# Will this change to a Trainium2 kernel pass its check?

The kernel runs 3 model parts in a row (fnetb, mingru, cerebras) on the 8 cores of one Trainium2 chip. It is written with Tile and Bass and kept as a source tree under src/, which a build step joins into one file. The check builds it, runs it in the instruction-level simulator with the race detector on, and compares the outputs with a reference. The source before the change passes.

## The change

~~~diff
--- a/src/cerebras/mix.py
+++ b/src/cerebras/mix.py
@@ -16,8 +16,7 @@
             for s in (2 * half, 2 * half + 1):
                 lhsT, rhs = mem["values"][:, q, 128 * s : 128 * s + 128], mem["weights_t"][:, s, 4 * q : 4 * q + 4]
                 ins = c.PE.matmul(out[:, 4 * q : 4 * q + 4], lhsT=lhsT, rhs=rhs, start=False, stop=q == 47 and s == 3, skip_group_check=True)
-    c.marks["mixed"] = c.pe, c.pe.by(ins)
-    wait(c.DVE, *c.pe.now)
+    wait(c.DVE, c.pe, c.pe.by(ins))
     v = c.dve.by(c.DVE.tensor_copy(mem["mix_t"][:], out[:, 0:192]))
     c.holds(c.pe, *c.names("new_v", "spread", "values", "weights_t"), out)
     c.holds(c.dve, mem["mix_t"], out)
@@ -27,6 +26,7 @@
     waits(c.POOL, [c.links.sent.now, c.links.lent.now])
     wait(c.POOL, *c.links.ends.now)
     wait(c.POOL, c.dve, mixed)
-    c.links.gather(c.links.mix, mem["all_mix"][:], mem["mix_t"][:], settle=False)
+    c.links.gather(c.links.mix, mem["all_mix"][:], mem["mix_t"][:], settle=False, read=c.links.mix_sent)
+    c.marks["mix sent"] = c.links.mix_sent.now
     c.holds(c.pool, mem["mix_t"], mem["all_mix"])
 
--- a/src/cerebras/out.py
+++ b/src/cerebras/out.py
@@ -23,10 +23,10 @@
     wait(c.DVE, c.pe, summed)
     c.DVE.tensor_copy(x[:, 0:96].bitcast(BF), out)
     v = c.dve.by(c.DVE.bn_stats(x[:, 96:102], out))
-    c.marks["summed"] = c.dve, v
     c.dve.by(c.DVE.tensor_copy(mem["x_own"][:], out))
     wait(c.POOL, c.dve, v)
-    c.links.gather(c.links.x, mem["all_x"][:], x[:])
+    c.links.gather(c.links.x, mem["all_x"][:], x[:], read=c.links.x_sent)
+    c.marks["x sent"] = c.links.x_sent.now
     c.holds(c.dve, x, mem["x_own"], c.bank[0])
     c.holds(c.pool, x, mem["all_x"])
 
--- a/src/common/exchange.py
+++ b/src/common/exchange.py
@@ -20,6 +20,7 @@
         self.sent, self.lent, self.cast, self.read = (tick(n) for n in ("sent", "lent", "cast", "read"))
         self.pair, self.shared = ([tick(f"{n}{e}") for e in range(4)] for n in ("pair", "shared"))
         self.ends, self.mix, self.x = (tick(n) for n in ("ends_in", "mix_in", "x_in"))
+        self.mix_sent, self.x_sent = tick("mix_sent"), tick("x_sent")
         self.shares = tick("shares_in")
         self.rows, self.stats, self.slices = (tick(n) for n in ("rows_in", "stats_in", "slices_in"))
         self.hello = tick("hello")
@@ -33,13 +34,13 @@
         arrived.arrives(16)
         read.arrives(16)
         return c.pool.by(c.POOL.nop())
-    def gather(self, arrived, theirs, mine, settle=True, pattern="R p f -> S p R f"):
-        c, G = self.core, self.core.POOL
-        G.remote_dma_broadcast_einops(theirs, mine, arrived.sem, self.cast.sem, repeat=pattern)
-        self.cast.arrives(G.remote_dma_broadcast_local_sem_inc)
+    def gather(self, arrived, theirs, mine, settle=True, pattern="R p f -> S p R f", read=None):
+        c, G, read = self.core, self.core.POOL, read or self.cast
+        G.remote_dma_broadcast_einops(theirs, mine, arrived.sem, read.sem, repeat=pattern)
+        read.arrives(G.remote_dma_broadcast_local_sem_inc)
         arrived.arrives(16)
         if settle:
-            wait(G, *self.cast.now)
+            wait(G, *read.now)
         c.pool.by(G.nop())
     def deal(self, arrived, theirs, mine):
         c, G = self.core, self.core.POOL
--- a/src/common/stream.py
+++ b/src/common/stream.py
@@ -1,12 +1,12 @@
 from src.common.arena import REGION
 from src.common.tick import Tick, wait, waits
 UNIT, UNITS, DEPTH = 1536, REGION["ring"][1] // 1536, 6
-RUN, SHORT = 1536, 512
+RUN = 1536
 PART = 2048
-def cut(out, source, most):
+def cut(out, source):
     shape = out.shape
     n, d = (1, shape[1]) if len(shape) == 2 else shape[1:]
-    run = most if 2 * d > most else None
+    run = RUN if 2 * d > RUN else None
     if len(shape) == 2:
         k = -(-2 * d // PART)
         return [(out[:, i * d // k : (i + 1) * d // k], source[:, i * d // k : (i + 1) * d // k], run) for i in range(k)]
@@ -22,7 +22,7 @@
     def __init__(self, core):
         self.core, self.ticks = core, [Tick(core.tc, f"load{i}") for i in range(DEPTH)]
         self.rows, self.loads, self.by_name, self.next, self.head, self.issued = [], [], {}, 0, 0, 0
-        self.flown, self.run = [], RUN
+        self.flown = []
         self.placed = {}
     def list(self, rows):
         for row in rows:
@@ -37,8 +37,6 @@
             self.rows.append(load)
             self.loads.append(load)
             self.by_name[name] = load
-    def cut_at(self, run):
-        self.run = run
     def pump(self):
         while self.next < len(self.rows) and self.write(self.rows[self.next]):
             self.next += 1
@@ -59,7 +57,7 @@
         return True
     def fly(self, out, source, tensor, free):
         c, raised = self.core, []
-        for to, piece, run in cut(out, source, self.run):
+        for to, piece, run in cut(out, source):
             tick = self.ticks[len(self.flown) % DEPTH]
             if len(self.flown) >= DEPTH:
                 wait(c.SP, *self.flown[-DEPTH])
--- a/src/plan.py
+++ b/src/plan.py
@@ -1,7 +1,6 @@
 from src.cerebras import config as cerebras_config
 from src.cerebras import plan as cerebras
 from src.common import columns, consts, shared
-from src.common.stream import RUN, SHORT
 from src.common.tick import wait
 from src.fnetb import config as fnetb_config
 from src.fnetb import plan as fnetb
@@ -27,6 +26,6 @@
     rows = [lambda: wait(core.SP, *core.table[2].now), *tables, *early_rows, *(row for pair in zip(first, small) for row in pair), *first[len(small) :]]
     rows += [*gates[1:], *keys(2, 4), *y, *o, *keys(4, 7), *gated[:2], *early(0, 2), *keys(7, 10), *gated[2:], *gated_down, *early(2, 8)]
     rows += [*keys(10, 16), *later(8, 10), *heads[:6], *later(10, 12), *heads[6:], *later(12, 16), *dense[:4]]
-    rows += [("mixed",), lambda: core.stream.cut_at(SHORT), *dense[4:7], ("summed",), *dense[7:9], lambda: core.stream.cut_at(RUN), *dense[9:]]
+    rows += [("mix sent",), *dense[4:5], ("x sent",), *dense[5:]]
     core.stream.list(rows)
 
~~~

## Review

The diff drops the marks "mixed" and "summed", adds "mix sent" and "x sent", and gives two gathers a private read tick. Starting from those names: which lines in src set, read or wait for marks, the cast tick, and the gather call?

~~~text
$ grep -rnE 'marks|"mixed"|"summed"|\.cast\b|gather\(|links\.(mix|x)\b|cut_at|SHORT' src
src/schedule.py:136:    wait(c.POOL, *c.links.cast.now)
src/common/core.py:23:        self.marks = {}
src/common/stream.py:4:RUN, SHORT = 1536, 512
src/common/stream.py:40:    def cut_at(self, run):
src/common/stream.py:53:            if row[0] in c.marks:
src/common/stream.py:54:                wait(c.SP, *c.marks[row[0]])
src/common/stream.py:55:            return row[0] in c.marks
src/common/exchange.py:20:        self.sent, self.lent, self.cast, self.read = (tick(n) for n in ("sent", "lent", "cast", "read"))
src/common/exchange.py:36:    def gather(self, arrived, theirs, mine, settle=True, pattern="R p f -> S p R f"):
src/common/exchange.py:38:        G.remote_dma_broadcast_einops(theirs, mine, arrived.sem, self.cast.sem, repeat=pattern)
src/common/exchange.py:39:        self.cast.arrives(G.remote_dma_broadcast_local_sem_inc)
src/common/exchange.py:42:            wait(G, *self.cast.now)
src/common/exchange.py:46:        G.remote_dma_broadcast_einops(theirs, mine, arrived.sem, self.cast.sem, rearrange="R p (S f) -> S p R f")
src/common/exchange.py:47:        self.cast.arrives(G.remote_dma_broadcast_local_sem_inc)
src/common/exchange.py:49:        wait(G, *self.cast.now)
src/fnetb/tokens.py:14:    c, out, v, ready = core, core.mem["mixed"], core.pe.n, []
src/fnetb/plan.py:5:    "angles": ("values", 14336, (128, 8, 512), BF), "x_rows": ("values", LATER, (128, 768), BF), "mixed": ("values", LATER + 3072, (128, 3, 512), BF),
src/fnetb/columns.py:8:        terms.append((mem["mixed"][:, i // 2, at : at + 128], rhs, ready[i // 2]))
src/fnetb/columns.py:12:    c.holds(c.pe, mem["mixed"])
src/plan.py:4:from src.common.stream import RUN, SHORT
src/plan.py:30:    rows += [("mixed",), lambda: core.stream.cut_at(SHORT), *dense[4:7], ("summed",), *dense[7:9], lambda: core.stream.cut_at(RUN), *dense[9:]]
src/mingru/carry.py:26:    c.links.gather(c.links.ends, mem["steps_t"][:, 1, :], mem["step_t"][:], False, "R p f -> S (R p) f")
src/cerebras/mix.py:19:    c.marks["mixed"] = c.pe, c.pe.by(ins)
src/cerebras/mix.py:30:    c.links.gather(c.links.mix, mem["all_mix"][:], mem["mix_t"][:], settle=False)
src/cerebras/widen.py:9:        wait(eng, *c.links.x.now)
src/cerebras/out.py:11:    wait(c.PE, *c.links.mix.now)
src/cerebras/out.py:26:    c.marks["summed"] = c.dve, v
src/cerebras/out.py:29:    c.links.gather(c.links.x, mem["all_x"][:], x[:])
~~~

The grep showed that marks are read at src/common/stream.py:53-55, that cast is waited at src/schedule.py:136, and that carry.py:26 also gathers on cast. How does the stream handle a mark row that is not yet set, and how does it release and cut loads?

~~~text
$ cat -n src/common/stream.py | sed -n '1,80p'
1	from src.common.arena import REGION
2	from src.common.tick import Tick, wait, waits
3	UNIT, UNITS, DEPTH = 1536, REGION["ring"][1] // 1536, 6
4	RUN, SHORT = 1536, 512
5	PART = 2048
6	def cut(out, source, most):
7	    shape = out.shape
8	    n, d = (1, shape[1]) if len(shape) == 2 else shape[1:]
9	    run = most if 2 * d > most else None
10	    if len(shape) == 2:
11	        k = -(-2 * d // PART)
12	        return [(out[:, i * d // k : (i + 1) * d // k], source[:, i * d // k : (i + 1) * d // k], run) for i in range(k)]
13	    if run:
14	        return [(out[:, i, :], source[:, i, :], run) for i in range(n)]
15	    step = -(-n // -(-2 * n * d // PART))
16	    return [(out[:, i : min(i + step, n), :], source[:, i : min(i + step, n), :], None) for i in range(0, n, step)]
17	class Load:
18	    def __init__(self, name, source, shape, units, at):
19	        self.name, self.source, self.shape, self.units, self.at = name, source, shape, units, at
20	        self.tensor, self.landed, self.freed = None, [], None
21	class Stream:
22	    def __init__(self, core):
23	        self.core, self.ticks = core, [Tick(core.tc, f"load{i}") for i in range(DEPTH)]
24	        self.rows, self.loads, self.by_name, self.next, self.head, self.issued = [], [], {}, 0, 0, 0
25	        self.flown, self.run = [], RUN
26	        self.placed = {}
27	    def list(self, rows):
28	        for row in rows:
29	            if callable(row) or len(row) != 4:
30	                self.rows.append(row)
31	                continue
32	            name, source, shape, units = row
33	            if self.head % UNITS + units > UNITS:
34	                self.head += UNITS - self.head % UNITS
35	            load = Load(name, source, shape, units, self.head)
36	            self.head += units
37	            self.rows.append(load)
38	            self.loads.append(load)
39	            self.by_name[name] = load
40	    def cut_at(self, run):
41	        self.run = run
42	    def pump(self):
43	        while self.next < len(self.rows) and self.write(self.rows[self.next]):
44	            self.next += 1
45	    def write(self, row):
46	        c = self.core
47	        if isinstance(row, Load):
48	            return self.ring_load(row)
49	        if callable(row):
50	            row()
51	            return True
52	        if len(row) == 1:
53	            if row[0] in c.marks:
54	                wait(c.SP, *c.marks[row[0]])
55	            return row[0] in c.marks
56	        if row[4] not in c.free:
57	            return False
58	        self.placed[row[0]] = self.fly(row[3], row[1], row[2], c.free[row[4]])
59	        return True
60	    def fly(self, out, source, tensor, free):
61	        c, raised = self.core, []
62	        for to, piece, run in cut(out, source, self.run):
63	            tick = self.ticks[len(self.flown) % DEPTH]
64	            if len(self.flown) >= DEPTH:
65	                wait(c.SP, *self.flown[-DEPTH])
66	            waits(c.SP, free)
67	            self.flown.append((tick, tick.by(c.SP.dma_start(out=to, in_=piece, max_dma_last_dim=run), 16)))
68	            raised.append(self.flown[-1])
69	            c.holds(tick, tensor)
70	        return raised
71	    def ring_load(self, load):
72	        c, i = self.core, self.issued
73	        over = [x for x in self.loads[:i] if x.at < load.at + load.units - UNITS and x.at + x.units > load.at - UNITS]
74	        if any(x.freed is None for x in over):
75	            return False
76	        load.tensor = c.mem.place(load.name, "ring", load.at % UNITS * UNIT, load.shape)
77	        load.landed = self.fly(load.tensor[:], load.source, load.tensor, [(c.pe, max(x.freed for x in over))] if over else [])
78	        self.issued += 1
79	        return True
80	    def use(self, *names):
~~~

The grep showed that src/common/exchange.py makes the ticks cast and sent and defines gather. How are ticks created, who increments cast, and which other sends settle on it?

~~~text
$ cat -n src/common/exchange.py | sed -n '1,80p'
1	from concourse.libnrt import PhysicalAddress
2	from concourse.replica_groups import get_dma_mask_from_physical, logical_to_physical_core_id
3	from src.common.tick import Tick, wait
4	ARMS = 128
5	def route(arm, rank):
6	    there = PhysicalAddress.from_phys(logical_to_physical_core_id(arm.logical - arm.logical % 8 + rank))
7	    return dict(pid=there.pnc, routing_id=there.rid, dma_engine_mask=get_dma_mask_from_physical(arm.pa.phys, there.phys))
8	def engines(to):
9	    return bin(to["dma_engine_mask"]).count("1")
10	def share_out(arm, rank):
11	    to, narrow = route(arm, rank), min(route(arm, r)["dma_engine_mask"] for r in range(8))
12	    if to["dma_engine_mask"] != narrow:
13	        to["dma_engine_mask"] &= ~narrow
14	    assert engines(to) == 8, to
15	    return to
16	class Links:
17	    def __init__(self, core):
18	        tick = lambda name: Tick(core.tc, name, fresh=True)
19	        self.core = core
20	        self.sent, self.lent, self.cast, self.read = (tick(n) for n in ("sent", "lent", "cast", "read"))
21	        self.pair, self.shared = ([tick(f"{n}{e}") for e in range(4)] for n in ("pair", "shared"))
22	        self.ends, self.mix, self.x = (tick(n) for n in ("ends_in", "mix_in", "x_in"))
23	        self.shares = tick("shares_in")
24	        self.rows, self.stats, self.slices = (tick(n) for n in ("rows_in", "stats_in", "slices_in"))
25	        self.hello = tick("hello")
26	        self.root = [tick(f"root{i}") for i in range(3)]
27	        self.reads = dict.fromkeys(range(8), 0)
28	        self.waited = dict.fromkeys(range(8), 0)
29	    def to_pair(self, arrived, read, theirs, mine):
30	        c = self.core
31	        for arm in c.POOL.switch_core_id(n=ARMS):
32	            c.POOL.remote_dma(theirs, mine, arrived.sem, read.sem, **route(arm, arm.logical % 8 ^ 1))
33	        arrived.arrives(16)
34	        read.arrives(16)
35	        return c.pool.by(c.POOL.nop())
36	    def gather(self, arrived, theirs, mine, settle=True, pattern="R p f -> S p R f"):
37	        c, G = self.core, self.core.POOL
38	        G.remote_dma_broadcast_einops(theirs, mine, arrived.sem, self.cast.sem, repeat=pattern)
39	        self.cast.arrives(G.remote_dma_broadcast_local_sem_inc)
40	        arrived.arrives(16)
41	        if settle:
42	            wait(G, *self.cast.now)
43	        c.pool.by(G.nop())
44	    def deal(self, arrived, theirs, mine):
45	        c, G = self.core, self.core.POOL
46	        G.remote_dma_broadcast_einops(theirs, mine, arrived.sem, self.cast.sem, rearrange="R p (S f) -> S p R f")
47	        self.cast.arrives(G.remote_dma_broadcast_local_sem_inc)
48	        arrived.arrives(16)
49	        wait(G, *self.cast.now)
50	        c.pool.by(G.nop())
51	    def arms(self, send, landed=None):
52	        c, after = self.core, dict(self.reads)
53	        for arm in c.POOL.switch_core_id(n=ARMS):
54	            rank = arm.logical % 8
55	            after[rank] = self.reads[rank] + send(arm, rank)
56	            if landed:
57	                if after[rank] > self.waited[rank]:
58	                    c.POOL.wait_ge(self.read.sem, after[rank])
59	                landed(rank)
60	        self.reads = after
61	        if landed:
62	            self.waited = dict(after)
63	        return c.pool.by(c.POOL.nop())
64	    def transfer(self, arm, rank, arrived, theirs, mine, by=route):
65	        to = by(arm, rank)
66	        self.core.POOL.remote_dma(theirs, mine, arrived.sem, self.read.sem, **to)
67	        return engines(to)
68	    def fan_out(self, arrived, theirs, mine, await_=()):
69	        G, transfer = self.core.POOL, self.transfer
70	        def send(arm, rank):
71	            return sum(transfer(arm, r, arrived, theirs, mine(r), share_out) for r in range(8)) if rank == 0 else 0
72	        def landed(rank):
73	            for tick in await_:
74	                G.wait_ge(tick.sem, 8)
75	        return self.arms(send, landed if await_ else None)
76	    def swap(self, arrived, theirs, mine):
77	        send = lambda arm, rank: sum(self.transfer(arm, r, arrived, theirs(rank % 2), mine(r)) for r in (rank, rank ^ 1))
78	        return self.arms(send, lambda rank: self.core.POOL.wait_ge(arrived.sem, 32))
79	    def to_root(self, i, theirs, mine):
80	        G, arrived = self.core.POOL, self.root[i]
~~~

Stream.write waits on SP for a mark only once set, and otherwise stops the list; the gather at exchange.py:36-43 previously settled on cast, which carried every broadcast. Possible hazards: a lost read wait for mix_t or x, a cast count now short for later waits, an SP stall, and ring queue pressure. At src/schedule.py:136, found by the grep, which order of phases and pumps holds?

~~~text
$ cat -n src/schedule.py | sed -n '120,199p'
120	def gated_part(c):
121	    mem = c.mem
122	    c.keys.flip("adada")
123	    summed = sums.receive(c, 2)
124	    c.stream.pump()
125	    wait(c.ACT, *c.rows_sent)
126	    ready = turn_over(c, 2, summed, mingru.EPS, False, mem["xt0"], mingru.MLP_GAIN, keep=mem["keep"], idle=16, function=F.Silu)
127	    counts = gated.up(c, mem["xt0"], ready)
128	    c.stream.pump()
129	    product = lambda s: out.product(c, s, "md", 8, lambda f: (c.dve, counts[f // 2, s]))
130	    sums.send(c, 3, product(1))
131	    product(0)
132	    c.keys.flip("adadada")
133	def hand_over(c):
134	    summed = sums.receive(c, 3)
135	    a, d = sums.copy(c, 0, c.mem["keep"], [n for _, n in summed])
136	    wait(c.POOL, *c.links.cast.now)
137	    wait(c.POOL, c.act, a)
138	    wait(c.POOL, c.dve, d)
139	    keep = c.mem["keep"]
140	    c.stream.pump()
141	    of = lambda t, r: t[64 * (r % 2) : 64 * (r % 2) + 64]
142	    c.links.fan_out(c.links.rows, c.mem["row_in"][:], lambda r: of(keep[:], r))
143	    counted = norm.stats(c, [keep[:, 0:384], keep[:, 384:768]], cerebras.EPS, True, [(c.act, a), (c.dve, d)])
144	    wait(c.POOL, *counted[0])
145	    stat = c.mem["stat"][:, 0:4]
146	    v = c.links.fan_out(c.links.stats, c.mem["stat_in"][:, 0:4], lambda r: of(stat, r), (c.links.rows, c.links.stats))
147	    x_slice, row_in = c.mem["x_slice"], c.mem["row_in"]
148	    c.sliced = c.links.swap(c.links.slices, lambda h: x_slice[64 * h : 64 * h + 64, :], lambda r: row_in[:, 192 * (r % 4) : 192 * (r % 4) + 192])
149	    c.holds(c.pool, *c.names("keep", "row_in", "x_slice", "stat", "stat_in"))
150	    c.holds(c.dve, keep)
151	    return v
152	def attention(c, arrived):
153	    mem = c.mem
154	    c.stream.pump()
155	    c.keys.flip("aaaaaaaddad")
156	    assert c.keys.n == BANKS
157	    c.stream.pump()
158	    normalized = intake.normalize(c, arrived)
159	    warm(c, 24)
160	    ready = intake.flip(c, normalized)
161	    warm(c, 6)
162	    q, k = heads.query_and_key(c, ready)
163	    preload(c, F.Exp)
164	    multiplied = scores.multiply(c, q, k)
165	    scored = scores.cached(c, c.keys, q)
166	    new = scores.new(c, multiplied)
167	    c.stream.pump()
168	    d, a, spread = weights.rows(c, scored, new)
169	    v = heads.value(c)
170	    ready = weights.columns(c, d, a)
171	    mix.new(c, spread, v)
172	    mixed = mix.cached(c, ready)
173	    preload(c, F.Sqrt)
174	    mix.exchange(c, mixed)
175	    c.stream.pump()
176	def dense_part(c):
177	    output.exchange(c, output.project(c))
178	    c.stream.pump()
179	    c.holds(c.pool, *c.parts[0])
180	    send_rows(c, 1)
181	    warm(c, 90)
182	    ready = widen.flip(c, widen.normalize(c))
183	    preload(c, F.Gelu_apprx_tanh)
184	    warm(c, 12)
185	    dense.exchange(c, dense.shares(c, ready))
186	    c.holds(c.pool, *c.parts[1])
187	    warm(c, 30)
188	    last.finish(c, dense.total(c), c.third)
~~~

The schedule lines 173-178 show a pump after each exchange, so marks set inside the two exchanges are seen by the next pump. Still open: whether mix_t and x now lose a settled read, and the semaphore supply. Where in src are mix_t, the x tile, all_mix, all_x and x_own placed, and what else lies in those regions?

~~~text
$ grep -rnE 'mix_t|all_mix|all_x|x_own|"x"|LATER|REGION|def place|def holds|def fetch|links\.deal|settle|dense\[|"d[0-9w]|mem\.place' src
src/common/arena.py:3:REGION = {"const": (0, 7168), "keys": (7168, 49152), "values": (56320, 49152), "ring": (105472, 67584), "act": (173056, 39744)}
src/common/arena.py:11:    def place(self, name, region, offset, shape, dtype=BF):
src/common/arena.py:12:        start, size = REGION[region]
src/common/core.py:29:    def holds(self, tick, *tensors):
src/common/stream.py:1:from src.common.arena import REGION
src/common/stream.py:3:UNIT, UNITS, DEPTH = 1536, REGION["ring"][1] // 1536, 6
src/common/stream.py:76:        load.tensor = c.mem.place(load.name, "ring", load.at % UNITS * UNIT, load.shape)
src/common/exchange.py:36:    def gather(self, arrived, theirs, mine, settle=True, pattern="R p f -> S p R f"):
src/common/exchange.py:41:        if settle:
src/fnetb/plan.py:2:LATER = 24576
src/fnetb/plan.py:5:    "angles": ("values", 14336, (128, 8, 512), BF), "x_rows": ("values", LATER, (128, 768), BF), "mixed": ("values", LATER + 3072, (128, 3, 512), BF),
src/fnetb/plan.py:6:    "gain_rows": ("values", LATER + 6144, (128, 768), BF), "bias_rows": ("values", LATER + 7680, (128, 768), BF),
src/fnetb/plan.py:7:    "wide": ("values", LATER + 9216, (128, 768), F32), "gain_row": ("act", 23040, (1, 768), BF), "bias_row": ("act", 24576, (1, 768), BF),
src/plan.py:10:def place(core):
src/plan.py:29:    rows += [*keys(10, 16), *later(8, 10), *heads[:6], *later(10, 12), *heads[6:], *later(12, 16), *dense[:4]]
src/plan.py:30:    rows += [("mixed",), lambda: core.stream.cut_at(SHORT), *dense[4:7], ("summed",), *dense[7:9], lambda: core.stream.cut_at(RUN), *dense[9:]]
src/mingru/plan.py:2:LATER = 24576
src/mingru/plan.py:4:    "state": ("values", LATER, (128, 6, 256), F32), "product": ("values", LATER + 6144, (128, 6, 256), F32),
src/mingru/plan.py:5:    "decay": ("values", LATER + 12288, (128, 4, 128), F32), "drop": ("values", LATER + 14336, (128, 4, 128), F32),
src/mingru/plan.py:6:    "feed": ("values", LATER + 16384, (128, 4, 128), F32), "side": ("values", LATER + 18432, (128, 6, 256), BF),
src/mingru/plan.py:7:    "last": ("values", LATER + 22528, (128, 2, 12), F32),
src/mingru/plan.py:8:    "step": ("values", LATER + 22624, (128, 12), F32), "carries": ("values", LATER + 23072, (128, 48), F32),
src/mingru/plan.py:9:    "carry": ("values", LATER + 23328, (128, 2, 6), F32), "joined": ("values", LATER + 23392, (128, 2, 48), F32),
src/cerebras/mix.py:21:    v = c.dve.by(c.DVE.tensor_copy(mem["mix_t"][:], out[:, 0:192]))
src/cerebras/mix.py:23:    c.holds(c.dve, mem["mix_t"], out)
src/cerebras/mix.py:30:    c.links.gather(c.links.mix, mem["all_mix"][:], mem["mix_t"][:], settle=False)
src/cerebras/mix.py:31:    c.holds(c.pool, mem["mix_t"], mem["all_mix"])
src/cerebras/widen.py:7:    c, mem, x, rows = core, core.mem, core.mem["all_x"], core.mem["wide_rows"]
src/cerebras/plan.py:7:    "all_mix": ("act", 26112, (128, 8, 192), BF),
src/cerebras/plan.py:8:    "all_x": ("act", 18432, (128, 8, 102), F32), "x_sent": ("act", 29600, (128, 102), F32), "h_t": ("act", 3072, (128, 12, 64), BF), "q_t": ("act", 4608, (128, 192), BF),
src/cerebras/plan.py:11:    "fourfold": ("act", 23040, (64, 3, 4, 128), BF), "weights_t": ("act", 34656, (128, 4, 192), BF), "mix_t": ("act", 36192, (128, 192), BF),
src/cerebras/plan.py:12:    "x_own": ("act", 37760, (128, 192), F32), "end_bias": ("act", 30368, (1, 192), BF),
src/cerebras/dense.py:50:    c.links.deal(c.links.shares, c.mem["came"][:], out[:])
src/cerebras/finish.py:7:    v = c.dve.by(c.DVE.tensor_tensor(mem["y_own"][:], c.bank[4][:, 0:192], mem["x_own"][:], op=A.add))
src/cerebras/finish.py:10:    c.holds(c.dve, *c.names("x_own", "y_own"), c.bank[4])
src/cerebras/out.py:14:        lhsT = mem["all_mix"][:, 2 * g : 2 * g + 2, :].rearrange("p r (b h) -> p h (r b)", h=3)[:, i]
src/cerebras/out.py:18:    c.holds(c.pe, *c.names("ident", "x_slice", "ones", "o_bias", "all_mix"), c.bank[0])
src/cerebras/out.py:27:    c.dve.by(c.DVE.tensor_copy(mem["x_own"][:], out))
src/cerebras/out.py:29:    c.links.gather(c.links.x, mem["all_x"][:], x[:])
src/cerebras/out.py:30:    c.holds(c.dve, x, mem["x_own"], c.bank[0])
(42 lines in all)
~~~

Exchange.py:18 builds each tick with fresh=True on a Tick class from src/common/tick.py. How is a semaphore allotted and what do by, arrives, now and wait do with counts?

~~~text
$ cat -n src/common/tick.py | sed -n '1,60p'
1	class Tick:
2	    def __init__(self, tc, name, fresh=False):
3	        self.sem = tc.alloc_semaphore(name, fresh=fresh)
4	        self.name, self.n, self.base, self.seen = name, 0, 0, {}
5	    def by(self, ins, k=1):
6	        ins.then_inc(self.sem, k)
7	        self.n += k
8	        return self.n
9	    def arrives(self, k):
10	        self.n += k
11	        return self.n
12	    @property
13	    def now(self):
14	        return self, self.n
15	def wait(eng, tick, value):
16	    if value > max(tick.base, tick.seen.get(id(eng), 0)):
17	        eng.wait_ge(tick.sem, value - tick.base)
18	        tick.seen[id(eng)] = value
19	def waits(eng, pairs):
20	    for tick, value in pairs:
21	        wait(eng, tick, value)
~~~

The wait function in src/common/tick.py skips a threshold already seen on the engine and subtracts tick.base; the grep put mix_t at act 36192 and x_sent at act 29600, with 384 and 408 bytes by their shapes. Which later tiles in this plan share those bytes?

~~~text
$ cat -n src/cerebras/plan.py | sed -n '1,60p'
1	from src.common.arena import BF, F32
2	TENSORS = {
3	    "v_bias": ("const", 5440, (1, 384), BF), "o_bias": ("const", 6208, (1, 192), BF), "ones32": ("const", 6592, (128, 1), F32),
4	    "quarter": ("const", 6624, (128, 192), BF),
5	    "flipped_keys": ("keys", 0, (128, 192, 128), BF), "values": ("values", 0, (128, 48, 512), BF),
6	    "row_in": ("act", 16896, (64, 768), BF), "rows_in": ("act", 23040, (64, 768), BF), "stat_in": ("act", 39584, (64, 8), F32),
7	    "all_mix": ("act", 26112, (128, 8, 192), BF),
8	    "all_x": ("act", 18432, (128, 8, 102), F32), "x_sent": ("act", 29600, (128, 102), F32), "h_t": ("act", 3072, (128, 12, 64), BF), "q_t": ("act", 4608, (128, 192), BF),
9	    "k_t": ("act", 4992, (128, 192), BF), "qk": ("act", 5376, (128, 192), F32), "new_v": ("act", 36608, (64, 384), BF),
10	    "spread": ("act", 37376, (64, 3, 64), BF), "scores": ("act", 0, (128, 192), F32), "weights": ("act", 768, (64, 384), BF),
11	    "fourfold": ("act", 23040, (64, 3, 4, 128), BF), "weights_t": ("act", 34656, (128, 4, 192), BF), "mix_t": ("act", 36192, (128, 192), BF),
12	    "x_own": ("act", 37760, (128, 192), F32), "end_bias": ("act", 30368, (1, 192), BF),
13	    "x_slice": ("act", 30752, (128, 192), BF), "peak": ("act", 31136, (64, 16), F32), "y_own": ("act", 31200, (128, 192), BF),
14	    "wide_rows": ("act", 31584, (128, 1536), BF), "h2_t": ("act", 0, (128, 12, 128), BF), "hidden3": ("act", 3072, (128, 6, 128), BF),
15	    "shares": ("act", 6144, (128, 1536), BF), "came": ("act", 9216, (128, 8, 192), BF),
16	}
17	def by_fours(source):
18	    return source.rearrange("b h s e -> (b h s e)").rearrange("(q p x) -> p q x", p=128, x=512)
19	def keys(ins, first, last):
20	    source = by_fours(ins["cerebras_k_past"])
21	    return [(f"key{i}", source[:, 3 * i : 3 * i + 3, :], (128, 3, 512), 2) for i in range(first, last)]
22	def values(ins, tensor, first, last, key):
23	    source = by_fours(ins["cerebras_v_past"])
24	    return [(f"value{i}", source[:, 3 * i : 3 * i + 3, :], tensor, tensor[:, 3 * i : 3 * i + 3, :], key) for i in range(first, last)]
25	def heads(ins):
26	    fours = lambda name: ins[name].rearrange("(k c p) d -> k p c d", p=128, c=4)
27	    return [(f"c{n}{k}", fours(f"cerebras_w_{n}")[k], (128, 4, 384), 2) for n in "qkv" for k in range(3)]
28	def dense(ins):
29	    up = ins["cerebras_w_up"].rearrange("(k c p) d -> k p c d", p=128, c=2)
30	    down = ins["cerebras_w_down"]
31	    rows = [("co", ins["cerebras_w_o"].rearrange("(c p) d -> p c d", p=128), (128, 12, 192), 3)]
32	    return rows + [(f"cu{k}", up[k], (128, 2, 768), 2) for k in range(6)] + [(f"cd{k}", down[128 * k : 128 * k + 128, :], (128, 1536), 2) for k in range(6)]
~~~

The diff replaces the marks among the dense rows at src/plan.py:30, keeps the order of those rows and drops the 512 cut. What stands ahead of those rows?

~~~text
$ cat -n src/plan.py | sed -n '1,50p'
1	from src.cerebras import config as cerebras_config
2	from src.cerebras import plan as cerebras
3	from src.common import columns, consts, shared
4	from src.common.stream import RUN, SHORT
5	from src.common.tick import wait
6	from src.fnetb import config as fnetb_config
7	from src.fnetb import plan as fnetb
8	from src.mingru import config as mingru_config
9	from src.mingru import plan as mingru
10	def place(core):
11	    for table in (consts.PLAN, columns.PLAN, shared.PLAN, fnetb.TENSORS, mingru.TENSORS, cerebras.TENSORS):
12	        core.mem.plan(table)
13	    core.columns.list(core.early, fnetb_config.COLUMNS)
14	    core.columns.list(core.small, mingru_config.COLUMNS + cerebras_config.COLUMNS)
15	def stream(core):
16	    ins, values = core.ins, core.mem["values"]
17	    keys = lambda first, last: cerebras.keys(ins, first, last)
18	    early = lambda a, b: cerebras.values(ins, values, a, b, "values, first half")
19	    later = lambda a, b: cerebras.values(ins, values, a, b, "values, second half")
20	    first = (("gain_row", "fnetb_g_b0"), ("bias_row", "fnetb_b_b0"), ("down_bias", "fnetb_b_m0down"))
21	    last = (("out_bias", "mingru_b_o"), ("v_bias", "cerebras_b_v"), ("o_bias", "cerebras_b_o"), ("end_bias", "cerebras_b_down"))
22	    early_rows = core.columns.loads(0) + [lambda v=v: consts.put(core, core.early, *v) for v in first]
23	    small = core.columns.loads(1) + [lambda v=v: consts.put(core, core.last, *v) for v in last]
24	    tables, up, down, gates, sides = fnetb.tables(ins), fnetb.up(ins), fnetb.down(ins), mingru.gates(ins), mingru.sides(ins)
25	    gated, gated_down, heads, dense = mingru.up(ins), mingru.down(ins), cerebras.heads(ins), cerebras.dense(ins)
26	    first, y, o = [*up, *down, *keys(0, 2), *gates[:1]], sides[:3], sides[3:]
27	    rows = [lambda: wait(core.SP, *core.table[2].now), *tables, *early_rows, *(row for pair in zip(first, small) for row in pair), *first[len(small) :]]
28	    rows += [*gates[1:], *keys(2, 4), *y, *o, *keys(4, 7), *gated[:2], *early(0, 2), *keys(7, 10), *gated[2:], *gated_down, *early(2, 8)]
29	    rows += [*keys(10, 16), *later(8, 10), *heads[:6], *later(10, 12), *heads[6:], *later(12, 16), *dense[:4]]
30	    rows += [("mixed",), lambda: core.stream.cut_at(SHORT), *dense[4:7], ("summed",), *dense[7:9], lambda: core.stream.cut_at(RUN), *dense[9:]]
31	    core.stream.list(rows)
~~~

Exchange.py:18 passes fresh=True and tick.py:16-17 uses tick.base. In src, who sets base, clears semaphores, or uses pump and stream.use, so that a mark not yet set or an added semaphore could matter?

~~~text
$ grep -rnE '\.base\b|clear|alloc_semaphore|fresh|pump\(|stream\.(use|done|free)|def (use|done|rows_sent|send_rows)|c\.third|c\.parts|SP\.' src
src/schedule.py:20:    c.parts = [[c.nc.dram_tensor(f"gather{i}{n}", [256, 768], BF) for n in range(4)] for i in (0, 1)]
src/schedule.py:21:    c.third = c.nc.dram_tensor("gather2", [128, 1536], BF)
src/schedule.py:29:    stores = [(wide(outs[i][256 * n : 256 * n + 256, :]), wide(part[:, :])) for i, parts in enumerate(c.parts) for n, part in enumerate(parts)]
src/schedule.py:30:    for some in (stores, [(outs[2][:, :], c.third[:, :])]):
src/schedule.py:36:                c.SP.dma_start(out=out, in_=source)
src/schedule.py:37:def send_rows(c, i):
src/schedule.py:38:    v = c.links.to_root(i, lambda r: c.parts[i][r // 2][128 * (r % 2) : 128 * (r % 2) + 128, :], c.mem["keep"][:])
src/schedule.py:40:    c.holds(c.pool, c.mem["keep"], *c.parts[i])
src/schedule.py:44:    c.stream.pump()
src/schedule.py:63:    c.stream.pump()
src/schedule.py:67:    c.stream.pump()
src/schedule.py:88:    c.stream.pump()
src/schedule.py:108:    c.stream.pump()
src/schedule.py:115:    c.stream.pump()
src/schedule.py:124:    c.stream.pump()
src/schedule.py:128:    c.stream.pump()
src/schedule.py:140:    c.stream.pump()
src/schedule.py:154:    c.stream.pump()
src/schedule.py:157:    c.stream.pump()
src/schedule.py:167:    c.stream.pump()
src/schedule.py:175:    c.stream.pump()
src/schedule.py:178:    c.stream.pump()
src/schedule.py:179:    c.holds(c.pool, *c.parts[0])
src/schedule.py:186:    c.holds(c.pool, *c.parts[1])
src/schedule.py:188:    last.finish(c, dense.total(c), c.third)
src/common/arena.py:7:        self.nc, self.base = nc, -(-nc.sbuf_base // 32) * 32
src/common/arena.py:18:        t = self.nc.alloc_sbuf_tensor_at(name, list(shape), dtype, offset=self.base + start + offset)
src/common/core.py:30:        assert tick.n > tick.base, tick.name
src/common/core.py:40:            t.base, t.seen = t.n, {}
src/common/core.py:48:            self.done.setdefault((tick.sem, n - tick.base), []).append(t[:])
src/common/core.py:50:            if t.n > t.base:
src/common/core.py:51:                self.done.setdefault((t.sem, t.n - t.base), [])
src/common/stream.py:42:    def pump(self):
src/common/stream.py:67:            self.flown.append((tick, tick.by(c.SP.dma_start(out=to, in_=piece, max_dma_last_dim=run), 16)))
src/common/stream.py:80:    def use(self, *names):
src/common/tick.py:2:    def __init__(self, tc, name, fresh=False):
src/common/tick.py:3:        self.sem = tc.alloc_semaphore(name, fresh=fresh)
src/common/tick.py:4:        self.name, self.n, self.base, self.seen = name, 0, 0, {}
src/common/tick.py:16:    if value > max(tick.base, tick.seen.get(id(eng), 0)):
src/common/tick.py:17:        eng.wait_ge(tick.sem, value - tick.base)
(73 lines in all)
~~~

The cerebras plan places no other tile over 36192-36576 or 29600-30008, and the wrapped ring lies apart. Core.py:29-51 holds base and a done map. Does the core reset or enumerate ticks so that mix_sent and x_sent could be missed, or does it close tensors by the last tick?

~~~text
$ cat -n src/common/core.py | sed -n '1,75p'
1	from src.common.arena import Arena
2	from src.common.columns import Columns
3	from src.common.exchange import Links
4	from src.common.stream import Stream
5	from src.common.tick import Tick
6	class Core:
7	    def __init__(self, tc, ins, outs):
8	        self.tc, self.nc, self.ins, self.outs = tc, tc.nc, ins, outs
9	        nc = tc.nc
10	        self.PE, self.ACT, self.DVE, self.POOL, self.SP = nc.tensor, nc.scalar, nc.vector, nc.gpsimd, nc.sync
11	        self.pe, self.act, self.dve, self.pool = (Tick(tc, n) for n in ("pe", "act", "dve", "pool"))
12	        self.first, self.early, self.small, self.last = (Tick(tc, n) for n in ("first", "early", "small", "last"))
13	        self.table = [Tick(tc, f"table{i}") for i in range(7)]
14	        self.mem = Arena(nc)
15	        self.bank = self.mem.banks
16	        self.columns = Columns(self)
17	        self.stream = Stream(self)
18	        self.links = Links(self)
19	        self.listed = [self.pe, self.act, self.dve, self.pool, self.first, self.early, self.small, self.last]
20	        self.listed += self.table + self.stream.ticks
21	        self.together = [self.first, self.early, self.small, self.last, *self.table]
22	        self.free = {}
23	        self.marks = {}
24	        self.evacuated = [[] for _ in range(8)]
25	        self.kept = 0
26	        self.held = {}
27	    def section(self, name):
28	        return Section(self, name)
29	    def holds(self, tick, *tensors):
30	        assert tick.n > tick.base, tick.name
31	        self.held.update({(id(t), tick.name): (tick, tick.n, t) for t in tensors})
32	    def names(self, *names):
33	        return [self.mem[n] for n in names]
34	class Section:
35	    def __init__(self, core, name):
36	        self.core, self.name = core, name
37	    def __enter__(self):
38	        c = self.core
39	        for t in c.listed:
40	            t.base, t.seen = t.n, {}
41	        self.done, c.held = {}, {}
42	        self.ctx = c.tc.tile_critical(name=self.name, done=self.done)
43	        return self.ctx.__enter__()
44	    def __exit__(self, *error):
45	        c = self.core
46	        for tick, n, t in c.held.values():
47	            n = tick.n if tick in c.together else n
48	            self.done.setdefault((tick.sem, n - tick.base), []).append(t[:])
49	        for t in c.listed:
50	            if t.n > t.base:
51	                self.done.setdefault((t.sem, t.n - t.base), [])
52	        return self.ctx.__exit__(*error)
~~~

Core.py:19-21 and 39-51 show that link ticks are not in listed, so their counts are never rebased, and that done lists the held tensors under their ticks. Still open: other tiles over act 36192-36576 and 29600-30008, and where a section ends. Which lines place act tiles from 28000 upward, open a section, or call a section's parts?

~~~text
$ grep -rnE 'section\(|"act", (2[89]|3[0-9])[0-9]{3}|(attention|dense_part|hand_over)\(|"keep": ' src
src/schedule.py:22:    with c.section("all layers"):
src/schedule.py:26:        attention(c, hand_over(c))
src/schedule.py:27:        dense_part(c)
src/schedule.py:133:def hand_over(c):
src/schedule.py:152:def attention(c, arrived):
src/schedule.py:176:def dense_part(c):
src/common/core.py:27:    def section(self, name):
src/common/shared.py:4:    "send": ("act", 12288, (128, 768), BF), "rows": ("act", 13824, (128, 768), BF), "keep": ("act", 15360, (128, 768), BF),
src/common/shared.py:6:    "stat": ("act", 39424, (128, 8), F32), "raw": ("act", 39456, (128, 12), F32), "spare": ("act", 39520, (128, 8), F32),
src/common/shared.py:7:    "square_sums": ("act", 39552, (128, 2), F32), "diag": ("act", 13824, (128, 128), BF),
src/mingru/plan.py:10:    "step_t": ("act", 35680, (12, 128), F32), "steps_t": ("act", 31584, (96, 2, 128), F32), "picked": ("act", 32608, (96, 128), F32), "opened": ("act", 3072, (128, 2, 256), BF),
src/cerebras/plan.py:6:    "row_in": ("act", 16896, (64, 768), BF), "rows_in": ("act", 23040, (64, 768), BF), "stat_in": ("act", 39584, (64, 8), F32),
src/cerebras/plan.py:8:    "all_x": ("act", 18432, (128, 8, 102), F32), "x_sent": ("act", 29600, (128, 102), F32), "h_t": ("act", 3072, (128, 12, 64), BF), "q_t": ("act", 4608, (128, 192), BF),
src/cerebras/plan.py:9:    "k_t": ("act", 4992, (128, 192), BF), "qk": ("act", 5376, (128, 192), F32), "new_v": ("act", 36608, (64, 384), BF),
src/cerebras/plan.py:10:    "spread": ("act", 37376, (64, 3, 64), BF), "scores": ("act", 0, (128, 192), F32), "weights": ("act", 768, (64, 384), BF),
src/cerebras/plan.py:11:    "fourfold": ("act", 23040, (64, 3, 4, 128), BF), "weights_t": ("act", 34656, (128, 4, 192), BF), "mix_t": ("act", 36192, (128, 192), BF),
src/cerebras/plan.py:12:    "x_own": ("act", 37760, (128, 192), F32), "end_bias": ("act", 30368, (1, 192), BF),
src/cerebras/plan.py:13:    "x_slice": ("act", 30752, (128, 192), BF), "peak": ("act", 31136, (64, 16), F32), "y_own": ("act", 31200, (128, 192), BF),
src/cerebras/plan.py:14:    "wide_rows": ("act", 31584, (128, 1536), BF), "h2_t": ("act", 0, (128, 12, 128), BF), "hidden3": ("act", 3072, (128, 6, 128), BF),
~~~

The same printed core lines leave the semaphore supply open, since exchange.py:18 allots each tick with fresh=True and the change adds two. Which lines in lib/concourse define alloc_semaphore and fresh, and do they bound the number?

~~~text
$ grep -rnE 'fresh|def alloc_semaphore|[Oo]ut of semaphores|no free semaphore|NUM_SEMAPHORES|num_semaphores' lib/concourse
(library or docs, not printed)
~~~

The greps placed no act tile later than mix_t over 36192-36576 among those from 28000 upward, and schedule.py:22-27 shows one section around both exchanges. The tile_rust.pyi lines 734-749 describe a finite supply of fresh semaphores but no remaining number was printed, so that stays open.

## Verdict

1. The change moves the mix and x broadcasts from the shared cast tick to mix_sent and x_sent, makes SP wait on these, lists one dense load between them instead of three, and drops the 512 cut.
2. Read of mix_t: the cast wait in the x gather covered it before. Now SP waits for mix_sent. Its bytes are 36192 to 36192+384=36576; the printed Cerebras tiles beside it are weights_t, ending at 36192, and new_v, starting at 36608, so no later overwrite was found. The x gather still settles on POOL with x_sent.
3. Counts: gather without a private read tick and deal add to cast.n with each send (exchange.py:38-49), so deal waits for the ends and deal increments. Mix and x each have one gather in the grep, so no other increment was found on the new ticks.
4. Blocking: stream.py:52-55 stops until a mark exists; schedule.py:174-178 sets each mark before a pump. dense[:4], with co first, stands ahead of the mix mark, so the x exchange likely does not need later loads. Ring loads keep their order and freed wait (stream.py:71-77).
5. Cut: cu rows have 2*768=1536, not above RUN, so run is None and two pieces remain; cd rows exceed it and remain two pieces.
6. Rebasing: link ticks are not in listed, and one section holds both parts.
7. Open: the number of fresh semaphores left was not read; two more likely fit. The kernel likely passes.

Forecast: passes.

## The check

~~~text
tile_stack_fnetb_mingru_cerebras.py: 51 modules, 1745 lines
Relative error of output 0 in the simulator: 3.646e-03
Relative error of output 1 in the simulator: 6.452e-03
Relative error of output 2 in the simulator: 7.542e-03
1 passed
~~~

## What the pass rests on

The check passed, so two fresh semaphores fit. Safety likely rests most on the private count: with mix and x both on cast, the SP wait for the mix sum could be met by x increments. Which lines in lib state when the detector raises SemaphoreRace?

~~~text
$ grep -rnE 'SemaphoreRace|semaphore race' lib/concourse
(library or docs, not printed)
~~~

The grep pointed to lib/concourse/race_detector.pyi line 42, which only names SemaphoreRace as a kind of RaceCondition, so the condition was not shown. Do the lines around it say whether a threshold that a later increment could meet is reported?

~~~text
$ cat -n lib/concourse/race_detector.pyi | sed -n '1,80p'
(library or docs, not printed)
~~~

The lines of race_detector.pyi name SemaphoreRace at 42 but did not state when it is raised. The private ticks are the choice to test: both gathers return to cast, and both marks follow cast, so reads stay waited for. Does the check then accept a partial wait on the shared count?

Private ticks keep the SP wait for the end of the mix read apart from the x read. With both gathers on cast, SP waits for the ends and mix sum, while POOL may send x before SP has passed, and settle=False leaves the mix read unawaited on POOL. Increments of the x broadcast could then meet the threshold in place of those of mix. The race detector should report SemaphoreRace on cast.

~~~diff
--- a/src/cerebras/mix.py
+++ b/src/cerebras/mix.py
@@ -27,6 +27,6 @@
     wait(c.POOL, *c.links.ends.now)
     wait(c.POOL, c.dve, mixed)
     c.links.gather(c.links.mix, mem["all_mix"][:], mem["mix_t"][:], settle=False, read=c.links.mix_sent)
-    c.marks["mix sent"] = c.links.mix_sent.now
+    c.marks["mix sent"] = c.links.cast.now
     c.holds(c.pool, mem["mix_t"], mem["all_mix"])
 
--- a/src/cerebras/out.py
+++ b/src/cerebras/out.py
@@ -26,7 +26,7 @@
     c.dve.by(c.DVE.tensor_copy(mem["x_own"][:], out))
     wait(c.POOL, c.dve, v)
     c.links.gather(c.links.x, mem["all_x"][:], x[:], read=c.links.x_sent)
-    c.marks["x sent"] = c.links.x_sent.now
+    c.marks["x sent"] = c.links.cast.now
     c.holds(c.dve, x, mem["x_own"], c.bank[0])
     c.holds(c.pool, x, mem["all_x"])
 
--- a/src/common/exchange.py
+++ b/src/common/exchange.py
@@ -35,7 +35,7 @@
         read.arrives(16)
         return c.pool.by(c.POOL.nop())
     def gather(self, arrived, theirs, mine, settle=True, pattern="R p f -> S p R f", read=None):
-        c, G, read = self.core, self.core.POOL, read or self.cast
+        c, G, read = self.core, self.core.POOL, self.cast
         G.remote_dma_broadcast_einops(theirs, mine, arrived.sem, read.sem, repeat=pattern)
         read.arrives(G.remote_dma_broadcast_local_sem_inc)
         arrived.arrives(16)
~~~

Semaphore race: the build should succeed and the simulator's race detector likely raises SemaphoreRace on cast, at the SP wait that follows the mix mark, because x increments are not ordered after it.

~~~text
tile_stack_fnetb_mingru_cerebras.py: 51 modules, 1745 lines
E   concourse.bass_interp.WorkerRaceCondition: Worker process crashed during simulation: 1 (exit code 1), 2 (exit code 1), 3 (exit code 1), 4 (exit code 1), 5 (exit code 1), 6 (exit code 1), 7 (exit code 1), 8 (exit code 1)
E   Worker 1 raised bass_rust.SemaphoreRace: Pool (I-7263) increments semaphore 124 from 32 to 48 and is not ordered after SP (I-7225)'s wait for it >= 32, which can be met by Pool (I-7221) (incremented it to 32) and also by this update: on hardware the wait may pass after either.
E   (The other workers' errors are in this exception's `raised`, and on stderr.)
1 failed
~~~

## Why

In the changed kernel the mix and x gathers count local reads on mix_sent and x_sent (src/common/exchange.py), and SP waits for each tick at its mark, so x increments cannot meet the mix wait; that version passed. The try put both gathers and both marks on cast. Worker 1 reported SemaphoreRace: SP's wait for semaphore 124 >= 32 could be met by Pool's increment to 32 and also by its unordered increment from 32 to 48. That 124 is cast is inferred from the counts. Both ticks were replaced at once, so x_sent's part is not isolated.

In these runs, SP's wait for an intermediate count of shared cast failed with a later increment unordered after it; SP's waits on private ticks held, as did the source before, where POOL waited on cast after sending x.

Read before the verdict: src/common/stream.py:1-80, src/common/exchange.py:1-80, src/schedule.py:120-199, src/common/tick.py:1-60, src/cerebras/plan.py:1-60, src/plan.py:1-50, src/common/core.py:1-75.
